# Will this change to a Trainium2 kernel pass its check?

The kernel runs 3 model parts in a row (dcn, ernie, nllbd) on the 8 cores of one Trainium2 chip. It is written with Tile and Bass and kept as a source tree under src/, which a build step joins into one file. The check builds it, runs it in the instruction-level simulator with the race detector on, and compares the outputs with a reference. The source before the change passes.

## The change

~~~diff
--- a/src/common/exchange.py
+++ b/src/common/exchange.py
@@ -41,16 +41,8 @@
         self._full(plan, len(distances) * each, [landing], late)
     def gather_half(self, *pieces, late=3000):
         each = self._each(4 * len(pieces))
-        slots = [self.free.pop(0) for p in range(4)]
-        for arm in self.tc.SwitchCoreId(POOL, n=NODE):
-            rank = arm.logical % 8
-            moves = [(2 * p + rank % 2, dst(rank // 2), src, each) for p in range(4) for dst, src in pieces]
-            routes = [Route(arm, to) for to, *_ in moves]
-            engines = share([r.mask & self.engines for r in routes], [m[3] for m in moves])
-            self.c.remote_dma_fused([r.transfer(m[1], m[2], e, slots[rank // 2]) for r, m, e in zip(routes, moves, engines)], local_sem=self.sent)
-        for p in range(4):
-            self.c.wait_inc(slots[p], len(pieces) * each, acquire=[dst(p) for dst, _ in pieces], expected_ns=late)
-        self.reads += 4 * len(pieces) * each
+        plan = lambda rank: [(2 * p + rank % 2, dst(rank // 2), src, each) for p in range(4) for dst, src in pieces]
+        self._full(plan, 4 * len(pieces) * each, [dst(p) for p in range(4) for dst, _ in pieces], late)
     def finish(self):
         self.c.wait_inc(self.sent, self.reads, block_collective=True)
     def scatter(self, plan, count, landing, late=3500):
--- a/src/common/stream.py
+++ b/src/common/stream.py
@@ -2,7 +2,7 @@
 from concourse import mybir
 from src.common.spmd import span
 SLOT = 4 * 1024
-PIECE, FAST, CALM, SLOW, SEMS = 2048, 12, 5, 3, 17
+PIECE, FAST, CALM, SLOW, SEMS = 2048, 9, 5, 3, 13
 def pieces(dst, src):
     rows, width = dst.shape[1], 2 * math.prod(dst.shape[2:])
     n = max(1, PIECE // width)
--- a/src/dcn/cross.py
+++ b/src/dcn/cross.py
@@ -12,13 +12,14 @@
         x = k[f"dcn.x{i}{'op'[peer]}"]
         project(k, self.acc, range(c.KT), [(w, 0, x, c.KT)], first=not peer, last=bool(peer))
         k.stream.release(f"dcn.c{i}.{peer}")
-    def finish(self):
+    def finish(self, seen=lambda *_: None):
         k, i, acc, nc = self.k, self.i, self.acc, self.k.nc
         first, xo = k["dcn.x0o"], k[f"dcn.x{i}o"]
         out, tmp = k.new(f"dcn.x{i + 1}o"), k.new("dcn.tmp")
         for m in range(c.KT):
             bias = k.dcn_vec.col(f"c{i}", m)
             nc.vector.scalar_tensor_tensor(tmp[:, m, :], acc(m), bias, first[:, m, :], op0=ALU.add, op1=ALU.mult)
+            seen(xo[:, m, :], tmp[:, m, :])
         nc.vector.tensor_tensor(out[:], tmp[:], xo[:], op=ALU.add)
         if i < 2:
             k.exchange.swap([(k[f"dcn.x{i + 1}p"][:], out[:])])
--- a/src/dcn/load.py
+++ b/src/dcn/load.py
@@ -14,11 +14,14 @@
     v = {n: k.ins[f"dcn_b_{n}"] for n in ("c0", "c1", "c2", "d2", "d3", "n")}
     v |= {"g": k.ins["dcn_g_n"], "d1": k.ins["dcn_b_d1"]}
     k.dcn_vec = Vectors(k, "dcn.vec", [(n, [a], a.shape[0] // 128) for n, a in v.items()], engine)
-def turn(k, h):
+def turn(k, h, banks):
     tiles, out = [k[f"dcn.n{i}"] for i in range(3)], k.new(("dcn.x0o", "dcn.x0p")[h])
-    pt = k.arena.bank(4 + h, (128, c.KT, c.ROWS), BF16, name="turn")
-    for kt in range(c.KT):
-        for t, (n, at, *_) in zip(tiles, c.row_tiles(0)):
-            k.nc.tensor.transpose(pt[:, kt, at : at + n], t[:, h, kt :: c.KT], k.ident[:n, :n])
-    (k.nc.scalar.copy if h else k.nc.vector.tensor_copy)(out[:], pt[:])
+    n = c.KT // 2
+    pts = [k.arena.bank(b, (128, n, c.ROWS), BF16, name="turn") for b in banks]
+    for t, (rows, at, *_) in zip(tiles, c.row_tiles(0)):
+        for kt in range(c.KT):
+            to = pts[kt // n][:, kt % n, at : at + rows]
+            k.nc.tensor.transpose(to, t[:, h, kt :: c.KT], k.ident[:rows, :rows])
+    for i, copy in enumerate((k.nc.vector.tensor_copy, k.nc.scalar.copy)):
+        copy(out[:, n * i : n * (i + 1)], pts[i][:])
 
--- a/src/dcn/norm.py
+++ b/src/dcn/norm.py
@@ -4,15 +4,21 @@
 ALU = mybir.AluOpType
 ACT = mybir.ActivationFunctionType
 HALVES = (slice(0, c.KT // 2), slice(c.KT // 2, c.KT))
-def center(k, bank):
-    nc, x = k.nc, k["dcn.x3o"]
-    own, send, cen, sq = (k.new("dcn." + n) for n in ("stat.o", "stat.s", "cen", "sq"))
-    ps = norms.column_sums(k, bank, [x[:]], c.ROWS)
-    nc.scalar.activation(own[:, 0, :], ps[:], ACT.Identity, scale=-1.0 / c.HALF)
-    for blocks in HALVES:
-        nc.vector.tensor_tensor(cen[:, blocks], x[:, blocks], norms.over(own[:, 0, :], c.KT // 2), op=ALU.add)
-        nc.scalar.activation(sq[:, blocks], cen[:, blocks], ACT.Square)
-    nc.scalar.activation(send[:, 0, :], ps[:], ACT.Identity, scale=1.0 / c.HALF)
+class Mean:
+    def __init__(self, k, bank):
+        self.k, self.n, self.sum = k, 0, k.arena.bank(bank, (128, c.ROWS), name="stat")
+    def add(self, *terms):
+        for x in terms:
+            self.n += 1
+            self.k.nc.tensor.matmul(self.sum[:], lhsT=self.k.ones[:], rhs=x, start=self.n == 1, stop=self.n == 2 * c.KT)
+    def center(self):
+        k, nc, x = self.k, self.k.nc, self.k["dcn.x3o"]
+        own, send, cen, sq = (k.new("dcn." + n) for n in ("stat.o", "stat.s", "cen", "sq"))
+        nc.scalar.activation(own[:, 0, :], self.sum[:], ACT.Identity, scale=-1.0 / c.HALF)
+        for blocks in HALVES:
+            nc.vector.tensor_tensor(cen[:, blocks], x[:, blocks], norms.over(own[:, 0, :], c.KT // 2), op=ALU.add)
+            nc.scalar.activation(sq[:, blocks], cen[:, blocks], ACT.Square)
+        nc.scalar.activation(send[:, 0, :], self.sum[:], ACT.Identity, scale=1.0 / c.HALF)
 def variance(k, bank):
     ps = norms.column_sums(k, bank, [k["dcn.sq"][:]], c.ROWS)
     own, send = k["dcn.stat.o"], k["dcn.stat.s"]
@@ -22,9 +28,11 @@
 def finish(k):
     nc, cen = k.nc, k["dcn.cen"]
     both, r, t = k.new("dcn.small"), k.new("dcn.r"), k.new("dcn.t")
-    nc.vector.tensor_tensor(both[:, 0:2, :], k["dcn.stat.o"][:], k["dcn.stat.p"][:], op=ALU.add)
+    own, peer = k["dcn.stat.o"], k["dcn.stat.p"]
     d, var, sq = (both[:, i, :] for i in range(3))
-    nc.vector.scalar_tensor_tensor(sq, d, 0.5, d, op0=ALU.mult, op1=ALU.mult)
+    nc.vector.tensor_tensor(d, own[:, 0, :], peer[:, 0, :], op=ALU.add)
+    nc.scalar.activation(sq, d, ACT.Square, scale=0.5**0.5)
+    nc.vector.tensor_tensor(var, own[:, 1, :], peer[:, 1, :], op=ALU.add)
     nc.vector.tensor_tensor(var, var, sq, op=ALU.add)
     norms.rstd(k, sq, var, c.EPS, scale=0.5, out=r[:])
     nc.vector.scalar_tensor_tensor(t[:], norms.over(d, c.KT), -0.5, cen[:], op0=ALU.mult, op1=ALU.add)
--- a/src/ernie/qkv.py
+++ b/src/ernie/qkv.py
@@ -10,6 +10,12 @@
     _scaled(k, 0, k["dcn.yo"][:, :, 64:])
     k.kv_acc = Accumulators(k, [KV], c.TOK, 2)
     _kv(k, 0)
+    k.square_sum = k.arena.bank(STAT, (128, c.TOK), name="stat")
+    _add(k, 0)
+def _add(k, half):
+    for i in range(half * c.KT, (half + 1) * c.KT):
+        x = k["ernie.sq"][:, i, :]
+        k.nc.tensor.matmul(k.square_sum[:], lhsT=k.ones[:], rhs=x, start=i == 0, stop=i == 2 * c.KT - 1)
 def _scaled(k, half, x):
     gx, sq = (k[n][:, half * c.KT : (half + 1) * c.KT, :] for n in ("ernie.gx", "ernie.sq"))
     norms.gain_and_square(k, x, gx, sq, k.ernie_vec.gains("g_a", half * c.KT), busy=half == 1)
@@ -29,12 +35,12 @@
     own, copies, tmp = k.new("ernie.k"), k.new("ernie.qs"), k.new("ernie.rope")
     raw = k.kv_acc.tiles[0][:, 0:1, :]
     nc.scalar.copy(copies[:, 1, 0:1], raw)
-    ps = norms.column_sums(k, STAT, [k["ernie.sq"][:]], c.TOK)
+    _add(k, 1)
     rot = turned(k, copies[:, 1, 0:1], ROT[1])
-    norms.rstd(k, r[:], ps[:], c.EPS, scale=1.0 / (2 * c.HALF), more=[(rs[:], k.root[:])])
+    norms.rstd(k, r[:], k.square_sum[:], c.EPS, scale=1.0 / (2 * c.HALF), more=[(rs[:], k.root[:])])
     ahead = _query(k, 0)
+    nc.vector.tensor_tensor(tab[:], k["ernie.tab"][:], norms.over(rs[:], 2), op=ALU.mult)
     v = values(k, r)
-    nc.vector.tensor_tensor(tab[:], k["ernie.tab"][:], norms.over(rs[:], 2), op=ALU.mult)
     rope(k, own[:], raw, rot, tmp[:, 1, :, 0:1])
     k.stream.release("ernie.kv")
     keys, all_v = k["ernie.keys"], k["ernie.v"]
--- a/src/schedule.py
+++ b/src/schedule.py
@@ -49,17 +49,17 @@
         for name in landing:
             k.new(name)
         shared = [k[n][:] for n in landing] + [k.y0[:, :], k.y1[:, :]]
+        load.vectors(k, nc.scalar)
         me, other = Core(nc.sync), Core(nc.scalar)
         x = load.tiles(k)
         load.fetch(k, x, 0, me, nc.sync)
         load.fetch(k, x, 1, other, nc.scalar)
-        load.vectors(k, nc.scalar)
         k.pipes = Pipes(tc)
         k.stream = Stream(tc, k.arena.sbuf_pool, k.arena.where["ring"], RING, nc.sync)
         dcn = dcn_plan.loads(ins, me)
         k.stream.follow(dcn)
         consts.build(k)
-        k.exchange = stack.enter_context(Exchange(tc, sems=29, shared=shared))
+        k.exchange = stack.enter_context(Exchange(tc, sems=26, shared=shared))
         norms.load_tables(k)
         stages(k, me, other)
 def stages(k, me, other):
@@ -67,6 +67,8 @@
         first_layer(k, me, other)
         early, late = ernie_config.EARLY, ernie_config.LATE
         qkv.own(k)
+        ernie_tables.build(k, 6)
+        warm.spin(k, 7, 20)
         qkv.peer(k)
         dcn_out.send(k, [4, 6, 7])
         k.nllbd_vec.cast(5)
@@ -99,10 +101,10 @@
             next(work, None)
 def first_layer(k, me, other):
     nc = k.nc
-    warm.spin(k, 7, 24)
-    load.turn(k, 0)
-    load.turn(k, 1)
-    both(cross.Layer(k, 0, [0, 1]), lambda: k.dcn_vec.cast(6))
+    warm.spin(k, 7, 28)
+    k.dcn_vec.cast(6)
+    load.turn(k, 0, [2, 3])
+    both(cross.Layer(k, 0, [0, 1]), lambda: load.turn(k, 1, [4, 5]))
     d1 = deep.First(k, [2, 3, 4, 5])
     d1.part(0)
     d1.part(1)
@@ -119,12 +121,12 @@
     k.stream.follow(ernie[3:] + nllbd[2:])
     c2 = cross.Layer(k, 2, [0, 1])
     c2.part(0)
-    ernie_tables.build(k, 6)
     c2.part(1)
-    c2.finish()
+    mean = norm.Mean(k, 2)
+    c2.finish(mean.add)
     second, h2 = deep.Own(k, "d2", k["dcn.h1o"], [4, 5], 2), k.new("dcn.h2o")
     second.product(0)
-    norm.center(k, 2)
+    mean.center()
     second.product(1)
     for bank in range(2):
         second.close(bank)
~~~

## Review

The diff moves load.vectors, k.dcn_vec.cast(6), and ernie_tables.build(k, 6), and adds a warm.spin(k, 7, 20), in src/schedule.py. In what order do the first two stand among the other stages before the change?

~~~text
$ cat -n src/schedule.py | sed -n '30,109p'
30	    "late.attn": {"early.attn", "early.mlp", "nllbd.mem", "nllbd.run"},
31	    "late.mlp": {"early.mlp", "nllbd.mem", "nllbd.run"},
32	}
33	RING = 27
34	def buffers():
35	    ring = [("ring", (128, RING * SLOT // 2), BF16, STAGES[0], STAGES[-1])]
36	    fixed = [(n, s, d, STAGES[0], STAGES[-1]) for n, s, d in consts.BUFFERS]
37	    return ring + fixed + dcn_plan.BUFFERS + ernie_plan.BUFFERS + nllbd_plan.BUFFERS
38	def shards():
39	    return dcn_config.shards() | ernie_config.shards() | nllbd_config.shards()
40	def run(tc, ins, outs):
41	    nc = tc.nc
42	    k = Kernel(tc, ins, outs)
43	    with ExitStack() as stack:
44	        k.arena = Arena(tc, STAGES, buffers(), BESIDE)
45	        k.arena.open(stack)
46	        k.y0 = nc.dram_tensor("y0_rank0", [1024, 1024], BF16)
47	        k.y1 = nc.dram_tensor("y1_rank0", [768, 1024], BF16)
48	        landing = dcn_plan.SHARED + ernie_plan.SHARED + nllbd_plan.SHARED
49	        for name in landing:
50	            k.new(name)
51	        shared = [k[n][:] for n in landing] + [k.y0[:, :], k.y1[:, :]]
52	        me, other = Core(nc.sync), Core(nc.scalar)
53	        x = load.tiles(k)
54	        load.fetch(k, x, 0, me, nc.sync)
55	        load.fetch(k, x, 1, other, nc.scalar)
56	        load.vectors(k, nc.scalar)
57	        k.pipes = Pipes(tc)
58	        k.stream = Stream(tc, k.arena.sbuf_pool, k.arena.where["ring"], RING, nc.sync)
59	        dcn = dcn_plan.loads(ins, me)
60	        k.stream.follow(dcn)
61	        consts.build(k)
62	        k.exchange = stack.enter_context(Exchange(tc, sems=29, shared=shared))
63	        norms.load_tables(k)
64	        stages(k, me, other)
65	def stages(k, me, other):
66	    with k.tc.manual_schedule(engines={ET.PE, ET.Activation, ET.DVE, ET.Pool, ET.SP}):
67	        first_layer(k, me, other)
68	        early, late = ernie_config.EARLY, ernie_config.LATE
69	        qkv.own(k)
70	        qkv.peer(k)
71	        dcn_out.send(k, [4, 6, 7])
72	        k.nllbd_vec.cast(5)
73	        nllbd_tables.mask(k)
74	        steps(k.memory, 1)
75	        work = other_work(k, late)
76	        fill = lambda gap: [work[step]() for step in FILL.get(gap, ())]
77	        front(k, early, fill)
78	        layer.run(k, [4, 5, 6, 7], fill, lambda: stored_early(k), lambda: stored_late(k, fill))
79	        k.exchange.finish()
80	FILL = {
81	    "mo": ["attend"] * 2,
82	    "x1": ["attend"] * 2,
83	    "up": ["attend"],
84	    "pp": ["attend"] * 2,
85	    "over": ["attend"] * 2 + ["own"],
86	    "softmax 0": ["peer"],
87	    "m0": ["send x1"],
88	    "y0": ["norm"],
89	    "norm c": ["up 0", "up 1"],
90	    "m1": ["join 0 1", "up 2", "up 3"],
91	    "y1": ["join 2 3", "up 4"],
92	    "norm m": ["up 5"],
93	    "hid": ["join 4 5", "down 0", "down 1"],
94	    "end": ["send pp", "add"],
95	}
96	def steps(work, n=None):
97	    for _ in work if n is None else range(n):
98	        if n is not None:
99	            next(work, None)
100	def first_layer(k, me, other):
101	    nc = k.nc
102	    warm.spin(k, 7, 24)
103	    load.turn(k, 0)
104	    load.turn(k, 1)
105	    both(cross.Layer(k, 0, [0, 1]), lambda: k.dcn_vec.cast(6))
106	    d1 = deep.First(k, [2, 3, 4, 5])
107	    d1.part(0)
108	    d1.part(1)
109	    d1.finish()
~~~

Line 105 runs cast(6) between the layer-0 halves; the diff's last hunk takes build(k, 6) from between the c2 halves, and an earlier hunk puts it after qkv.own. The diff moves both, so memory stages matter. What do lines 1-32 give as the stages and sharing?

~~~text
$ cat -n src/schedule.py | sed -n '1,32p'
1	from contextlib import ExitStack
2	from concourse import mybir
3	from src.common import consts, norms, warm
4	from src.common.arena import Arena
5	from src.common.exchange import Exchange
6	from src.common.kernel import Kernel
7	from src.common.pipeline import Pipes
8	from src.common.spmd import Core
9	from src.common.stream import CALM, SLOT, SLOW, Stream
10	from src.dcn import config as dcn_config
11	from src.dcn import cross, deep, load, norm
12	from src.dcn import out as dcn_out
13	from src.dcn import plan as dcn_plan
14	from src.ernie import attention, mlp, oproj, qkv
15	from src.ernie import config as ernie_config
16	from src.ernie import out as ernie_out
17	from src.ernie import plan as ernie_plan
18	from src.ernie import tables as ernie_tables
19	from src.nllbd import config as nllbd_config
20	from src.nllbd import inputs, layer, memory
21	from src.nllbd import plan as nllbd_plan
22	from src.nllbd import tables as nllbd_tables
23	BF16 = mybir.dt.bfloat16
24	ET = mybir.EngineType
25	STAGES = [
26	    *("dcn.load", "dcn.c0", "dcn.d1", "dcn.c1", "dcn.d2", "dcn.d3", "ernie.qkv"),
27	    *("early.attn", "early.mlp", "nllbd.mem", "nllbd.run", "late.attn", "late.mlp"),
28	]
29	BESIDE = {
30	    "late.attn": {"early.attn", "early.mlp", "nllbd.mem", "nllbd.run"},
31	    "late.mlp": {"early.mlp", "nllbd.mem", "nllbd.run"},
32	}
~~~

Lines 100-109 of src/schedule.py end inside first_layer; the diff's last hunk lies further on. What runs between c2.part(0), where build(k, 6) stood, and qkv.own(k) on line 69, and which banks are named on the way?

~~~text
$ cat -n src/schedule.py | sed -n '110,165p'
110	    ernie_tables.fetch(k, other, nc.scalar)
111	    both(cross.Layer(k, 1, [0, 1]))
112	    deep.share(k, "d2", k["dcn.h1o"], [6, 7])
113	    nllbd_tables.vectors(k, nc.scalar)
114	    nllbd_tables.fetch(k, nc.scalar)
115	    ernie, nllbd = ernie_plan.loads(k.ins, me), nllbd_plan.loads(k.ins, me)
116	    k.stream.depth = CALM
117	    k.stream.follow(nllbd[:2] + ernie[:3])
118	    k.stream.depth = SLOW
119	    k.stream.follow(ernie[3:] + nllbd[2:])
120	    c2 = cross.Layer(k, 2, [0, 1])
121	    c2.part(0)
122	    ernie_tables.build(k, 6)
123	    c2.part(1)
124	    c2.finish()
125	    second, h2 = deep.Own(k, "d2", k["dcn.h1o"], [4, 5], 2), k.new("dcn.h2o")
126	    second.product(0)
127	    norm.center(k, 2)
128	    second.product(1)
129	    for bank in range(2):
130	        second.close(bank)
131	        second.relu(bank, h2, "d2")
132	    norm.variance(k, 3)
133	    deep.share(k, "d3", h2, [6, 7])
134	    norm.finish(k)
135	    third = deep.Own(k, "d3", h2, [0, 1, 2, 3], 1, "d3", "n")
136	    for m in range(dcn_config.KT):
137	        third.product(m)
138	    for m in range(dcn_config.KT):
139	        third.close(m)
140	    norm.output(k, third.acc)
141	    k.memory = memory.run(k, [6, 7], [2, 3])
142	    steps(k.memory, 4)
143	def both(layer, between=lambda: None):
144	    layer.part(0)
145	    between()
146	    layer.part(1)
147	    layer.finish()
148	def other_work(k, part):
149	    out = oproj.Output(k, part, [0, 1])
150	    up, down = mlp.Up(k, part, [(2, 3), (0, 1)]), mlp.Down(k, part, [[0, 1, 2, 3]] * 2)
151	    def norm():
152	        norms.load_tables(k)
153	        oproj.peer(k, part, 2)
154	    def half(i):
155	        down.product(i)
156	        down.keep(i)
157	    def send():
158	        down.exchange()
159	        k.stream.release(*("ernie." + n for n in ("o", "gate", "up", "down")))
160	    def add():
161	        down.add()
162	        ernie_out.turn(k, part, [0, 1, 2, 3])
163	        k.done2 = ernie_out.send(k, part)
164	    work = {"attend": lambda: steps(k.attention, 1), "own": lambda: out.product(0), "peer": lambda: out.product(1)}
165	    work |= {"send x1": out.send, "norm": norm, "send pp": send, "add": add}
~~~

Lines 110-142 show that deep.share on banks 6 and 7 (line 133) and memory.run(k, [6, 7], [2, 3]) (line 141) stand between the old and new places of ernie_tables.build, among others. From line 122: which tiles does build read, and what does it write?

~~~text
$ cat -n src/ernie/tables.py | sed -n '1,60p'
1	import numpy as np
2	from concourse import mybir
3	from src.common.spmd import span
4	from src.common.stream import fetch as fetch_group
5	from src.common.vectors import Vectors
6	from src.ernie import config as c
7	BF16 = mybir.dt.bfloat16
8	ALU = mybir.AluOpType
9	def fetch(k, core, engine):
10	    n, tq = k.new("ernie.tab.n"), k.new("ernie.tq")
11	    moves = [
12	        (n[:, 2 * i + t, :], c.rows_of(k.ins[name], t * c.TILE, c.TILE, span(core.pair, 1)))
13	        for i, name in enumerate(("ernie_cos", "ernie_sin"))
14	        for t in range(2)
15	    ]
16	    rows = np.arange(c.HEADS * c.ROWS) % c.ROWS * c.STRIDE
17	    places = rows[None, :, None] + c.ROWS * c.STRIDE * np.arange(2) + np.arange(4)[:, None, None]
18	    table = k.nc.inline_tensor(places.astype(np.float32))
19	    moves.append((tq[:], table[span(core.pair, 1)].rearrange("o n e -> (o n) e")))
20	    fetch_group(k.tc, engine, k.tc.alloc_semaphore("ernie_tables"), moves, [n, tq])
21	    own, other = core.halves(c.HALF)
22	    items = [(n, [k.ins["ernie_" + n][span(at, c.HALF)] for at in (own, other)], c.KT) for n in ("g_a", "g_m")]
23	    k.ernie_vec = Vectors(k, "ernie.vec", items, engine)
24	def build(k, bank):
25	    nc = k.nc
26	    k.ernie_vec.cast(bank)
27	    dup, n, tab = k.new("ernie.tab.d"), k["ernie.tab.n"], k.new("ernie.tab")
28	    pairs = n[:].rearrange("p a (f o) -> p (a f) o", o=1).broadcast_to([c.TILE, 4 * c.DIM // 2, 2])
29	    nc.vector.tensor_copy(dup[:].rearrange("p a (f o) -> p (a f) o", o=2), pairs)
30	    pt = k.arena.bank(bank, (128, 4, c.TILE), BF16, name="turn")
31	    for i in range(4):
32	        nc.tensor.transpose(pt[:, i, :], dup[:, i, :], k.ident[: c.TILE, : c.TILE])
33	    nc.scalar.copy(tab[:].rearrange("p a (t n) -> p (a t) n", t=2), pt[:])
34	    rotation(k)
35	    tk, mask, tq = k.new("ernie.tk"), k.new("ernie.mask"), k["ernie.tq"]
36	    nc.gpsimd.iota(tk[:], pattern=[[1, 4], [c.STRIDE, c.KEYS]], base=0, channel_multiplier=0, allow_small_or_imprecise_dtypes=True)
37	    for e in range(2):
38	        nc.vector.tensor_scalar(mask[:, e], tk[:], tq[:, e : e + 1], c.NEG, op0=ALU.is_gt, op1=ALU.mult)
39	def rotation(k):
40	    nc, r = k.nc, k.new("ernie.turn")
41	    view = r[:].rearrange("p (f o) -> p f o", o=2)
42	    nc.gpsimd.memset(r[:], 0.0)
43	    for at, fill, base in ((0, -1.0, -1), (1, 1.0, 0)):
44	        nc.gpsimd.affine_select(
45	            out=view[:, :, at], in_=view[:, :, at], pattern=[[-2, 64]], compare_op=ALU.not_equal, fill=fill, base=base, channel_multiplier=1
46	        )
~~~

Line 26 has build call k.ernie_vec.cast(bank), and lines 27-43 allocate ernie.tab.d, ernie.tab, ernie.tk, ernie.mask and ernie.turn. The diff shows qkv.own's _scaled taking k.ernie_vec.gains, and own now precedes build. What does Vectors.gains return before cast has run, and does it wait, fail or read?

~~~text
$ cat -n src/common/vectors.py | sed -n '1,60p'
1	from concourse import mybir
2	from src.common.stream import fetch
3	class Vectors:
4	    def __init__(self, k, name, items, engine):
5	        self.k, self.at, self.groups, moves = k, {}, [], []
6	        self.raw, self.tile = k.new(name + ".raw"), k.new(name + ".cols")
7	        self.short = k.new(name + ".short") if name + ".short" in k.arena.specs else None
8	        for key, views, m in items:
9	            if not self.groups or self.groups[-1][0] != m:
10	                self.groups.append([m, 0])
11	            g = len(self.groups) - 1
12	            self.at[key] = g, self.groups[g][1]
13	            for v in views:
14	                row = self.groups[g][1]
15	                moves.append((self.rows(g)[row : row + 1], v.rearrange("(o n) -> o n", o=1)))
16	                self.groups[g][1] += 1
17	        self.first = [0]
18	        for m, rows in self.groups:
19	            self.first.append(self.first[-1] + m * even(rows))
20	        fetch(k.tc, engine, k.tc.alloc_semaphore(name.replace(".", "_")), moves, [self.raw])
21	    def rows(self, g):
22	        at = 128 * sum(m for m, _ in self.groups[:g])
23	        return self.raw[:, at : at + 128 * self.groups[g][0]]
24	    def cast(self, bank):
25	        nc, n = self.k.nc, self.first[-1]
26	        pt = self.k.arena.bank(bank, (128, n), mybir.dt.bfloat16, name="turn")
27	        for g, (m, rows) in enumerate(self.groups):
28	            for b in range(m):
29	                at = self.first[g] + b * even(rows)
30	                nc.tensor.transpose(pt[:, at : at + rows], self.rows(g)[:rows, b::m], self.k.ident[:rows, :rows])
31	        for g, (m, rows) in enumerate(self.groups):
32	            blocks = slice(self.first[g], self.first[g + 1])
33	            tiles = [t[:, blocks].rearrange("p (m r) -> p m r", m=m)[:, :, :rows] for t in (pt, self.tile, self.short) if t]
34	            for out in tiles[1:]:
35	                nc.vector.tensor_copy(out, tiles[0])
36	    def place(self, key, index):
37	        g, row = self.at[key]
38	        view, b = divmod(index, self.groups[g][0])
39	        return self.first[g] + b * even(self.groups[g][1]) + row + view
40	    def col(self, key, index=0):
41	        i = self.place(key, index)
42	        return self.tile[:, i : i + 1]
43	    def gains(self, key, first):
44	        at, step = self.place(key, first), even(self.groups[self.at[key][0]][1])
45	        tile = lambda n: self.tile if n == 1 else self.short
46	        return lambda i, n: tile(n)[:, at + step * i : at + step * (i + n - 1) + 1 : step]
47	    def seed(self, accs, *keys):
48	        nc, ident = self.k.nc, self.k.ident
49	        for m in range(accs.blocks):
50	            for i, key in enumerate(keys):
51	                g, row = self.at[key]
52	                step, n = self.groups[g]
53	                pick = ident[:n, row : row + 1].broadcast_to([n, accs.used])
54	                start = i == 0 and accs.opens_bank(m)
55	                nc.tensor.matmul(accs(m), lhsT=self.rows(g)[:n, m::step], rhs=pick, start=start, stop=False)
56	def even(n):
57	    return n + n % 2
~~~

Lines 31-35 of src/common/vectors.py, in cast, fill self.tile and self.short, and lines 43-46 return slices of them with no test that cast ran. qkv.own with _scaled from the diff therefore hinges on another cast. Which lines of src/ cast a vector, use ernie_vec or ernie.vec, or call tables.build?

~~~text
$ grep -rnE '\.cast\(|ernie_vec|ernie\.vec|tables\.build|gain_and_square|qkv\.own|ernie\.tab"|ernie\.turn|ernie\.mask|ernie\.tab\.' src
src/ernie/tables.py:10:    n, tq = k.new("ernie.tab.n"), k.new("ernie.tq")
src/ernie/tables.py:23:    k.ernie_vec = Vectors(k, "ernie.vec", items, engine)
src/ernie/tables.py:26:    k.ernie_vec.cast(bank)
src/ernie/tables.py:27:    dup, n, tab = k.new("ernie.tab.d"), k["ernie.tab.n"], k.new("ernie.tab")
src/ernie/tables.py:35:    tk, mask, tq = k.new("ernie.tk"), k.new("ernie.mask"), k["ernie.tq"]
src/ernie/tables.py:40:    nc, r = k.nc, k.new("ernie.turn")
src/ernie/plan.py:9:    ("ernie.vec.raw", (4, 512), BF16, "dcn.load", "dcn.d3"),
src/ernie/plan.py:10:    ("ernie.vec.cols", (128, 16), F32, "dcn.load", "late.mlp"),
src/ernie/plan.py:11:    ("ernie.vec.short", (128, 16), BF16, "dcn.load", "late.mlp"),
src/ernie/plan.py:12:    ("ernie.tab.n", (c.TILE, 4, c.DIM // 2), BF16, "dcn.load", "dcn.d3"),
src/ernie/plan.py:13:    ("ernie.tab.d", (c.TILE, 4, c.DIM), BF16, "dcn.load", "dcn.d3"),
src/ernie/plan.py:14:    ("ernie.tab", (128, 2, c.TOK), BF16, "dcn.load", QKV),
src/ernie/plan.py:16:    ("ernie.turn", (128, 128), BF16, "dcn.load", QKV),
src/ernie/plan.py:19:    ("ernie.mask", (128, 2, 4, c.KEYS), BF16, "dcn.load", ATTN),
src/ernie/attention.py:26:                nc.tensor.matmul(ps[:, n - 1], lhsT=k.ident[:], rhs=k["ernie.mask"][:, s % 2], start=False, stop=True)
src/ernie/qkv.py:15:    norms.gain_and_square(k, x, gx, sq, k.ernie_vec.gains("g_a", half * c.KT), busy=half == 1)
src/ernie/qkv.py:37:    nc.vector.tensor_tensor(tab[:], k["ernie.tab"][:], norms.over(rs[:], 2), op=ALU.mult)
src/ernie/qkv.py:65:        k.nc.tensor.matmul(rot[:, i, :], lhsT=k["ernie.turn"][:], rhs=copy[:, i, :], start=i == 0, stop=i == n - 1)
src/ernie/oproj.py:29:    norms.gain_and_square(k, x, gx, sq, k.ernie_vec.gains("g_m", half * c.KT))
src/schedule.py:69:        qkv.own(k)
src/schedule.py:72:        k.nllbd_vec.cast(5)
src/schedule.py:105:    both(cross.Layer(k, 0, [0, 1]), lambda: k.dcn_vec.cast(6))
src/schedule.py:122:    ernie_tables.build(k, 6)
src/common/norms.py:18:def gain_and_square(k, x, gx, sq, gain, busy=False):
~~~

The grep shows line 26 of src/ernie/tables.py as the one cast of ernie_vec, after qkv.py line 15 in the new order. src/ernie/plan.py lines 9, 12 and 13 also end ernie.vec.raw, ernie.tab.n and ernie.tab.d at dcn.d3, before ernie.qkv. Which other tiles start at ernie.qkv and end where in this plan?

~~~text
$ cat -n src/ernie/plan.py | sed -n '1,60p'
1	from concourse import mybir
2	from src.common.stream import Load, halves, packed
3	from src.common.spmd import span
4	from src.ernie import config as c
5	F32, BF16 = mybir.dt.float32, mybir.dt.bfloat16
6	BOTH = (128, 2 * c.KT, c.TOK)
7	QKV, ATTN = "ernie.qkv", "late.attn"
8	BUFFERS = [
9	    ("ernie.vec.raw", (4, 512), BF16, "dcn.load", "dcn.d3"),
10	    ("ernie.vec.cols", (128, 16), F32, "dcn.load", "late.mlp"),
11	    ("ernie.vec.short", (128, 16), BF16, "dcn.load", "late.mlp"),
12	    ("ernie.tab.n", (c.TILE, 4, c.DIM // 2), BF16, "dcn.load", "dcn.d3"),
13	    ("ernie.tab.d", (c.TILE, 4, c.DIM), BF16, "dcn.load", "dcn.d3"),
14	    ("ernie.tab", (128, 2, c.TOK), BF16, "dcn.load", QKV),
15	    ("ernie.tabr", (128, 2, c.TOK), F32, QKV, QKV),
16	    ("ernie.turn", (128, 128), BF16, "dcn.load", QKV),
17	    ("ernie.tq", (128, 2), F32, "dcn.load", "dcn.d3"),
18	    ("ernie.tk", (128, 4, c.KEYS), F32, "dcn.load", "dcn.d3"),
19	    ("ernie.mask", (128, 2, 4, c.KEYS), BF16, "dcn.load", ATTN),
20	    ("ernie.sq", BOTH, BF16, QKV, QKV),
21	    ("ernie.r", (128, c.TOK), F32, QKV, QKV),
22	    ("ernie.rs", (128, c.TOK), F32, QKV, QKV),
23	    ("ernie.gx", BOTH, BF16, QKV, QKV),
24	    ("ernie.k", (128, 1, c.TOK), BF16, QKV, "late.mlp"),
25	    ("ernie.vr", (128, c.TOK), BF16, QKV, QKV),
26	    ("ernie.vo", (c.KEYS, c.KEY_TILES, c.DIM), BF16, QKV, "late.mlp"),
27	    ("ernie.qs", (128, 2, 2, c.TOK), BF16, QKV, QKV),
28	    ("ernie.rope", (128, 2, 2, 2, c.TOK), BF16, QKV, QKV),
29	    ("ernie.keys", (128, 4, c.TOK), BF16, "dcn.load", ATTN),
30	    ("ernie.v", (128, c.KEY_TILES, c.DIM), BF16, "dcn.load", ATTN),
31	    ("ernie.q", (128, c.UNITS, c.HEADS, c.ROWS), BF16, QKV, ATTN),
32	    ("ernie.tops", (128, c.UNITS, 2), F32, QKV, ATTN),
33	]
34	SHARED = ["ernie.keys", "ernie.v"]
35	def part_buffers(part):
36	    n, tiles, name = part.n, part.units[0] // 2 + 1, part.name
37	    block = (128, c.KT, n)
38	    attn, rest = name + ".attn", name + ".mlp"
39	    own = [
40	        ("p", (128, 3, tiles, 128), BF16, attn, attn),
41	        ("pt", (128, 2, tiles, 128), BF16, attn, attn),
42	        ("work", (128, 128), F32, attn, attn),
43	        ("mo", (128, c.HEADS, n), BF16, attn, rest),
44	        ("x1", block, F32, rest, rest),
45	        ("x1o", block, BF16, rest, rest),
46	        ("gx", (128, 2 * c.KT, 2, n), BF16, rest, rest),
47	        ("sq", (128, 2 * c.KT, 2, n), BF16, rest, rest),
48	        ("r", (128, 2 * n), F32, rest, rest),
49	        ("act", (128, 2, 2, part.group, 2 * n), BF16, rest, rest),
50	        ("hid", (128, c.MT, 2 * n), BF16, rest, rest),
51	        ("part", (128, 2, 2, c.KT, n), BF16, rest, rest),
52	        ("yo", block, BF16, rest, rest),
53	        *((f"out{i}", (rows, c.HALF), BF16, rest, rest) for i, rows in enumerate(part.tiles)),
54	    ]
55	    landing = [("mp", (128, c.HEADS, n), BF16), ("x1p", (128, 3, c.KT, n), BF16), ("pp", (128, 4, c.KT, n), BF16)]
56	    own += [(s, shape, d, "dcn.load", rest) for s, shape, d in landing]
57	    return [(f"{name}.{s}", *spec) for s, *spec in own]
58	BUFFERS += part_buffers(c.EARLY) + part_buffers(c.LATE)
59	SHARED += [f"{p.name}.{s}" for p in (c.EARLY, c.LATE) for s in ("mp", "x1p", "pp")]
60	def loads(ins, core):
~~~

Lines 9, 12, 13, 17 and 18 end vec.raw, tab.n, tab.d, tq and tk at dcn.d3, while lines 15, 20-28, 31 and 32 hold tiles that start at ernie.qkv. schedule.py line 44 hands these to Arena. How does Arena place and open tiles, and does a later tile on the same bytes wait for the older?

~~~text
$ cat -n src/common/arena.py | sed -n '1,80p'
1	from concourse import bass, mybir
2	LIMIT = 207 * 1024
3	BANKS = 8
4	BANK_BYTES = 2048
5	def _size(shape, dtype):
6	    n = mybir.dt.size(dtype)
7	    for d in shape[1:]:
8	        n *= d
9	    return -(-n // 64) * 64
10	class Arena:
11	    def __init__(self, tc, stages, buffers, beside):
12	        self.tc, self.where, self.specs, self.when = tc, {}, {}, {}
13	        place = {name: i for i, name in enumerate(stages)}
14	        for name, shape, dtype, first, last in buffers:
15	            assert name not in self.specs, name
16	            self.specs[name] = (shape, dtype)
17	            used = set(stages[place[first] : place[last] + 1])
18	            self.when[name] = used, used.union(*(beside.get(s, ()) for s in used))
19	        self._place()
20	    def _meet(self, a, b):
21	        (a, near_a), (b, near_b) = self.when[a], self.when[b]
22	        return bool(a & near_b or b & near_a)
23	    def _place(self):
24	        size = {n: _size(*spec) for n, spec in self.specs.items()}
25	        for name in sorted(size, key=lambda n: (-size[n], n)):
26	            at = 0
27	            for lo, hi in sorted((self.where[o], self.where[o] + size[o]) for o in self.where if self._meet(o, name)):
28	                if at + size[name] <= lo:
29	                    break
30	                at = max(at, hi)
31	            self.where[name] = at
32	        self.top = max(self.where[n] + size[n] for n in size)
33	        assert self.top <= LIMIT, f"SBUF plan needs {self.top} bytes per partition: {sorted((-s, n) for n, s in size.items())[:50]}"
34	    def open(self, stack):
35	        self.sbuf_pool = stack.enter_context(self.tc.tile_pool(name="arena", bufs=1))
36	        self.psum_pool = stack.enter_context(self.tc.tile_pool(name="banks", bufs=1, space=bass.MemoryType.PSUM))
37	    def sb(self, name):
38	        shape, dtype = self.specs[name]
39	        return self.sbuf_pool.tile(list(shape), dtype, name=name.replace(".", "_"), offset=self.where[name])
40	    def bank(self, index, shape, dtype=mybir.dt.float32, name="acc"):
41	        assert _size(shape, dtype) <= BANK_BYTES and index < BANKS, (index, shape)
42	        return self.psum_pool.tile(list(shape), dtype, name=name, offset=index * BANK_BYTES)
~~~

Lines 23-31 and 39 of src/common/arena.py can place tiles whose stages do not meet on the same bytes, as pool tiles at fixed offsets; no wait shows there, so the library decides. From self.sbuf_pool.tile: where does lib/concourse treat releasing a tile at an overlapping offset, reading an unwritten tile, and a cycle of waits?

~~~text
$ grep -rnE 'uninit|unwritten|never written|before (any |being |it is )?writ|[Dd]eadlock|[Cc]ycle (in|of|detected)|after (it was |being )?release|overlap.*(release|tile)|not been written' lib/concourse
(library or docs, not printed)
~~~

The grep pointed to lib/concourse/tile_scheduler.py, lines 119-146, where tile_raise_deadlock calls the on_deadlock hook and then raises DeadlockException, or lets the hook's own exception through if the hook raises. From qkv.py line 15 and vectors.py line 35: what do the docs state about such a read, and about tiles at overlapping offsets?

~~~text
$ grep -rnE 'uninit|unwritten|no writer|never written|before.{0,30}(written|write)|first write|offset=|overlap.{0,60}(tile|release|wait)|release.{0,60}(overlap|last|slot)' docs
(library or docs, not printed)
~~~

The grep pointed to docs/trainium-docs/programming-models/02-tile.md lines 48-71: when a tile is placed with an offset, its first write is held until any tile whose write came earlier on those bytes has been used for the last time; no line covered a read of an unwritten tile. From that place: what happens when an old tile is used after a later tile has taken its bytes, or a tile is read before any write?

~~~text
$ cat -n docs/trainium-docs/programming-models/02-tile.md | sed -n '40,75p'
(library or docs, not printed)
~~~

Line 48 of 02-tile.md holds back the first write of a tile placed with an offset until any tile whose write came earlier on those bytes has had its last use; lines 40-75 did not show what a read before any write does. Does lib/concourse name such a read, that of qkv.py line 15 on ernie.vec.cols or short?

~~~text
$ grep -rnE '(tile|Tile|TILE).{0,60}(read|used|use).{0,30}(before|without|with no|no ).{0,30}(writ|alloc)|(read|reads).{0,25}(tile|slot).{0,40}(never|not yet|unwritten|no write|nothing wr|before)|[Rr]ead.?before.?(any.)?[Ww]rit' lib/concourse
(library or docs, not printed)
~~~

The grep printed one unrelated line, so that search settled nothing about such a read. The unwritten gains read stands on src/ lines; shared bytes of ernie.vec.raw and ernie.gx or ernie.sq stay open, since offsets were not worked out. Does the check report the unwritten read in the simulator, or does the build find a cycle first?

## Verdict

1. The change moves ernie_tables.build(k, 6) from schedule.py line 122 to a place after qkv.own(k) on line 69. 2. Line 26 of ernie/tables.py, inside build, is the one cast of ernie_vec that the grep over src/ listed. 3. Lines 31-35 of common/vectors.py, inside cast, fill ernie.vec.cols and ernie.vec.short. Lines 43-46, gains, return slices of them without a test. 4. qkv.own calls _scaled for half 0, and qkv.py line 15 hands those gains to gain_and_square. Before, build stood ahead of own under manual_schedule (line 66). Now the read stands ahead of its write, and nothing in the listings makes the read wait for that later write. This risk weighs most: the read is of unwritten SBUF. 5. Open: ernie/plan.py lines 9, 12, 13, 17 and 18 end vec.raw, tab.n, tab.d, tq and tk at dcn.d3, while build now uses them at ernie.qkv. Arena may place ernie.gx or ernie.sq on their bytes; then, by 02-tile.md line 48, a first write there would wait for the last use of whichever of them had been written earlier, and the build might stop with a deadlock. Offsets were not worked out, so this is the main rival. 6. Open, not read: the exchange with 26 semaphores and gather_half through _full, stream depth 9 with 13 semaphores, the stat tiles of Mean and of square_sum, and the turn banks. 7. Likely outcome: the build orders the kernel and the simulator reports the unwritten read.

Forecast: bad read.

## The check

~~~text
tile_stack_dcn_ernie_nllbd.py: 39 modules, 1662 lines
E   concourse.bass_interp.WorkerFailure: Worker process crashed during simulation: 1 (exit code 1), 2 (exit code 1), 5 (exit code 1), 6 (exit code 1), 7 (exit code 1), 8 (exit code 1)
E   Worker 1 raised RuntimeError: Attempt to read data for sbuf tensor ernie_vec_cols_624 (id: 57) accessed memory that's uninitialized [len(self.mem_ids) = 168]
E   caused by RuntimeError: in instruction I-1808: OpDebugInfo(OpDebugInfoData { op_name: None, tensorizer_id: None, filename: Some("tile_stack_dcn_ernie_nllbd.py"), lineno: Some(409), bass_funcname: Some("common_norms__gain_and_square"), kernel_name: Some("test_tile_stack_dcn_ernie_nllbd:timed_kernel"), 
E   (The other workers' errors are in this exception's `raised`, and on stderr.)
1 failed
~~~

## Finding the cause

The forecast of a bad read held: worker 1 read ernie_vec_cols uninitialized inside gain_and_square, and the build found no cycle. Worker 1 alone is quoted in the output shown. Which tensors and errors does check.log give for the other workers, and is any tensor but ernie_vec_cols named?

~~~text
$ grep -rnE 'uninitialized|potentially conflicting|RaceCondition|SemaphoreRace|Deadlock|deadlocked' check.log
33:RuntimeError: Attempt to read data for sbuf tensor ernie_vec_cols_624 (id: 57) accessed memory that's uninitialized [len(self.mem_ids) = 168]
51:RuntimeError: Attempt to read data for sbuf tensor ernie_vec_cols_624 (id: 57) accessed memory that's uninitialized [len(self.mem_ids) = 168]
69:RuntimeError: Attempt to read data for sbuf tensor ernie_vec_cols_624 (id: 57) accessed memory that's uninitialized [len(self.mem_ids) = 168]
87:RuntimeError: Attempt to read data for sbuf tensor ernie_vec_cols_624 (id: 57) accessed memory that's uninitialized [len(self.mem_ids) = 168]
105:RuntimeError: Attempt to read data for sbuf tensor ernie_vec_cols_624 (id: 57) accessed memory that's uninitialized [len(self.mem_ids) = 168]
123:RuntimeError: Attempt to read data for sbuf tensor ernie_vec_cols_624 (id: 57) accessed memory that's uninitialized [len(self.mem_ids) = 168]
138:E   Worker 1 raised RuntimeError: Attempt to read data for sbuf tensor ernie_vec_cols_624 (id: 57) accessed memory that's uninitialized [len(self.mem_ids) = 168]
~~~

Each of the six tracebacks in check.log names ernie_vec_cols and no other tensor stands in that list. A cast ahead of qkv.own needs a bank. From qkv.py line 15 and the diff: which banks do KV and STAT name, and what does own open and leave for peer?

~~~text
$ cat -n src/ernie/qkv.py | sed -n '1,60p'
1	from concourse import mybir
2	from src.common import norms
3	from src.common.matmul import Accumulators, blocked, project
4	from src.ernie import config as c
5	F32, BF16 = mybir.dt.float32, mybir.dt.bfloat16
6	ALU = mybir.AluOpType
7	KV, STAT, Q, ROT = 4, 5, (6, 7, 0, 1), (2, 3)
8	def own(k):
9	    k.new("ernie.gx"), k.new("ernie.sq")
10	    _scaled(k, 0, k["dcn.yo"][:, :, 64:])
11	    k.kv_acc = Accumulators(k, [KV], c.TOK, 2)
12	    _kv(k, 0)
13	    k.square_sum = k.arena.bank(STAT, (128, c.TOK), name="stat")
14	    _add(k, 0)
15	def _add(k, half):
16	    for i in range(half * c.KT, (half + 1) * c.KT):
17	        x = k["ernie.sq"][:, i, :]
18	        k.nc.tensor.matmul(k.square_sum[:], lhsT=k.ones[:], rhs=x, start=i == 0, stop=i == 2 * c.KT - 1)
19	def _scaled(k, half, x):
20	    gx, sq = (k[n][:, half * c.KT : (half + 1) * c.KT, :] for n in ("ernie.gx", "ernie.sq"))
21	    norms.gain_and_square(k, x, gx, sq, k.ernie_vec.gains("g_a", half * c.KT), busy=half == 1)
22	def _kv(k, half):
23	    w = k.stream.get("ernie.kv")[:, half].rearrange("p m k c -> p k m c")
24	    project(k, k.kv_acc, range(2), [(w, 0, k["ernie.gx"][:, half * c.KT :], c.KT)], first=half == 0, last=half == 1)
25	def _query(k, g):
26	    acc = Accumulators(k, [Q[g]], c.TOK, 2)
27	    w = [blocked(t[:]) for t in k.stream.both("ernie.q")]
28	    project(k, acc, range(2), [(w[h], 0, k["ernie.gx"][:, h * c.KT :], c.KT) for h in range(2)], column=2 * g)
29	    return acc.tiles[0][:]
30	def peer(k):
31	    nc = k.nc
32	    _scaled(k, 1, k["dcn.yp"][:])
33	    _kv(k, 1)
34	    r, rs, tab = k.new("ernie.r"), k.new("ernie.rs"), k.new("ernie.tabr")
35	    own, copies, tmp = k.new("ernie.k"), k.new("ernie.qs"), k.new("ernie.rope")
36	    raw = k.kv_acc.tiles[0][:, 0:1, :]
37	    nc.scalar.copy(copies[:, 1, 0:1], raw)
38	    _add(k, 1)
39	    rot = turned(k, copies[:, 1, 0:1], ROT[1])
40	    norms.rstd(k, r[:], k.square_sum[:], c.EPS, scale=1.0 / (2 * c.HALF), more=[(rs[:], k.root[:])])
41	    ahead = _query(k, 0)
42	    nc.vector.tensor_tensor(tab[:], k["ernie.tab"][:], norms.over(rs[:], 2), op=ALU.mult)
43	    v = values(k, r)
44	    rope(k, own[:], raw, rot, tmp[:, 1, :, 0:1])
45	    k.stream.release("ernie.kv")
46	    keys, all_v = k["ernie.keys"], k["ernie.v"]
47	    k.exchange.gather_half(
48	        (lambda pair: keys[:, pair], own[:, 0]), (lambda pair: all_v[pair * c.KEYS : (pair + 1) * c.KEYS], v[:])
49	    )
50	    q = k.new("ernie.q")
51	    for g in range(4):
52	        raw, copy = ahead, copies[:, g % 2]
53	        nc.scalar.copy(copy, raw)
54	        ahead = _query(k, g + 1) if g < 3 else None
55	        rot = turned(k, copy, ROT[g % 2])
56	        out = q[:, :, 2 * g : 2 * g + 2, :].rearrange("p s h n -> p h s n")
57	        rope(k, out, raw, rot, tmp[:, g % 2])
58	    k.stream.release("ernie.q.0", "ernie.q.1")
59	def values(k, r):
60	    raw, v = k.new("ernie.vr"), k.new("ernie.vo")
~~~

Line 7 puts KV on bank 4 and STAT on bank 5, so own leaves bank 6 alone; line 21 hands over the gains before build's cast. gather_half on lines 47-49 lies after the failed read and the diff rewrote it onto _full. How does _full take semaphores and count arrivals?

~~~text
$ cat -n src/common/exchange.py | sed -n '1,80p'
1	from concourse import mybir
2	from src.common.routes import ENGINES, NODE, Route, engines_in, share
3	CHIP = [list(range(8))]
4	POOL = [mybir.EngineType.Pool]
5	WIDE = 0xFFFF
6	class Exchange:
7	    def __init__(self, tc, sems, shared):
8	        self.tc, self.engines = tc, WIDE
9	        self.guard = tc.collective(replica_groups=CHIP, sems=sems, shared_outs=shared)
10	    def __enter__(self):
11	        self.c = self.guard.__enter__()
12	        self.sent, *self.free = self.c.sems
13	        self.reads = 0
14	        return self
15	    def __exit__(self, *args):
16	        return self.guard.__exit__(*args)
17	    def _send(self, slot, plan, done=None):
18	        for arm in self.tc.SwitchCoreId(POOL, n=NODE):
19	            moves = plan(arm.logical % 8)
20	            if not moves:
21	                continue
22	            routes = [Route(arm, to) for to, *_ in moves]
23	            scale = 2 if any(len(engines_in(r.mask)) < ENGINES for r in routes) and len({m[0] for m in moves}) == 1 else 1
24	            engines = share([r.mask & self.engines for r in routes], [m[3] // scale for m in moves])
25	            transfers = [r.transfer(m[1], m[2], e, slot) for r, m, e in zip(routes, moves, engines)]
26	            self.c.remote_dma_fused(transfers, local_sem=done)
27	    def _full(self, plan, used, landing, late):
28	        slot = self.free.pop(0)
29	        self._send(slot, plan, self.sent)
30	        self.c.wait_inc(slot, used, acquire=landing, expected_ns=late)
31	        self.reads += used
32	    def _each(self, n):
33	        return len(engines_in(self.engines)) // n
34	    def swap(self, pairs, late=3000):
35	        each = self._each(len(pairs))
36	        plan = lambda rank: [(rank ^ 1, dst, src, each) for dst, src in pairs]
37	        self._full(plan, each * len(pairs), [d for d, _ in pairs], late)
38	    def die(self, landing, source, distances, late=3000):
39	        each, first = self._each(len(distances)), distances[0]
40	        plan = lambda rank: [(rank ^ q, landing[:, q - first], source(rank, q), each) for q in distances]
41	        self._full(plan, len(distances) * each, [landing], late)
42	    def gather_half(self, *pieces, late=3000):
43	        each = self._each(4 * len(pieces))
44	        plan = lambda rank: [(2 * p + rank % 2, dst(rank // 2), src, each) for p in range(4) for dst, src in pieces]
45	        self._full(plan, 4 * len(pieces) * each, [dst(p) for p in range(4) for dst, _ in pieces], late)
46	    def finish(self):
47	        self.c.wait_inc(self.sent, self.reads, block_collective=True)
48	    def scatter(self, plan, count, landing, late=3500):
49	        slot = self.free.pop(0)
50	        self._send(slot, plan)
51	        self.c.wait_inc(slot, count, acquire=landing, expected_ns=late)
52	    def to_rank0(self, pieces):
53	        slot, total = self.free.pop(0), 0
54	        for rank in range(8):
55	            total += sum(s for *_, s in pieces(rank)) // (1 if rank < 4 else 2)
56	        self._send(slot, lambda rank: [(0, dst, src, s) for dst, src, s in pieces(rank)])
57	        return slot, total
58	    def on_rank0(self, waits, engine_types, body):
59	        for arm in self.tc.SwitchCoreId(POOL + engine_types, n=NODE):
60	            if arm.logical % 8 == 0:
61	                for slot, total, buf in waits:
62	                    self.c.wait_inc(slot, total, acquire=[buf])
63	                body()
64	    def gather_all(self, dst, src, late=3500):
65	        self._broadcast(dst, src, late, repeat="R p f -> S p R f")
66	    def turn_all(self, dst, src, late=3500):
67	        self._broadcast(dst, src, late, rearrange="R p S f -> S p R f")
68	    def _broadcast(self, dst, src, late, **pattern):
69	        slot = self.free.pop(0)
70	        inc = self.c.remote_dma_broadcast_einops(dst, src, remote_sem=slot, local_sem=self.sent, **pattern)
71	        self.c.wait_inc(slot, inc, acquire=[dst], expected_ns=late)
72	        self.reads += self.tc.nc.gpsimd.remote_dma_broadcast_local_sem_inc
~~~

Lines 27-31 and 42-45 show one slot taken per gather, with used equal to 4 times the pieces times each, so the rewritten gather_half counts alike. The cure left is the cast. With cast(6) back between the c2 halves and the rest of build left after qkv.own, does the check pass?

The message names ernie_vec_cols, read uninitialized in gain_and_square. qkv.own reaches it through _scaled, line 21 of src/ernie/qkv.py, which passes k.ernie_vec.gains("g_a", 0). Those slices come from lines 43-46 of src/common/vectors.py. Lines 31-35 there, in cast, write the tile, and the one call for ernie_vec is line 26 of src/ernie/tables.py, inside build. The last hunk of src/schedule.py took build(k, 6) out from between the c2 halves, and an earlier hunk put it behind qkv.own. The gains are thus read before any write in program order. ernie.tab and ernie.turn are read in peer, after build, so the cast is the part of build that own needs.

~~~diff
--- a/src/ernie/tables.py
+++ b/src/ernie/tables.py
@@ -23,7 +23,6 @@
     k.ernie_vec = Vectors(k, "ernie.vec", items, engine)
 def build(k, bank):
     nc = k.nc
-    k.ernie_vec.cast(bank)
     dup, n, tab = k.new("ernie.tab.d"), k["ernie.tab.n"], k.new("ernie.tab")
     pairs = n[:].rearrange("p a (f o) -> p (a f) o", o=1).broadcast_to([c.TILE, 4 * c.DIM // 2, 2])
     nc.vector.tensor_copy(dup[:].rearrange("p a (f o) -> p (a f) o", o=2), pairs)
--- a/src/schedule.py
+++ b/src/schedule.py
@@ -121,6 +121,7 @@
     k.stream.follow(ernie[3:] + nllbd[2:])
     c2 = cross.Layer(k, 2, [0, 1])
     c2.part(0)
+    k.ernie_vec.cast(6)
     c2.part(1)
     mean = norm.Mean(k, 2)
     c2.finish(mean.add)
~~~

The build likely orders the kernel again, since the cast returns to its former place and bank and the other tables stay where this build accepted them. The gains are then written before qkv.own, and the check likely passes; a further fault behind the first read remains possible.

~~~text
tile_stack_dcn_ernie_nllbd.py: 39 modules, 1662 lines
Relative error of output 0 in the simulator: 4.449e-03
Relative error of output 1 in the simulator: 5.387e-03
Relative error of output 2 in the simulator: 6.326e-03
1 passed
~~~

The fix was run again with one part left out at a time (lines of the changed kernel):
- src/ernie/tables.py:26: not needed, the check passes without it.
- src/schedule.py:124: needed, the last part left.

What is left of the fix, which passes:

~~~diff
--- a/src/schedule.py
+++ b/src/schedule.py
@@ -121,6 +121,7 @@
     k.stream.follow(ernie[3:] + nllbd[2:])
     c2 = cross.Layer(k, 2, [0, 1])
     c2.part(0)
+    k.ernie_vec.cast(6)
     c2.part(1)
     mean = norm.Mean(k, 2)
     c2.finish(mean.add)
~~~

## Why

The change to src/schedule.py moved ernie_tables.build(k, 6) from between the c2 halves to a place after qkv.own(k). Line 26 of src/ernie/tables.py, inside build, was the one cast of ernie_vec in the changed source, and cast fills ernie.vec.cols and ernie.vec.short. qkv.own passes the g_a gains to gain_and_square through _scaled, so their read stood ahead of that cast. The check reported ernie_vec_cols read uninitialized in gain_and_square. The runs isolate this: adding k.ernie_vec.cast(6) between the c2 halves was enough to pass, with build left after qkv.own and its own cast left in place.

Read before the verdict: src/schedule.py:30-109, src/schedule.py:1-32, src/schedule.py:110-165, src/ernie/tables.py:1-60, src/common/vectors.py:1-60, src/ernie/plan.py:1-60, src/common/arena.py:1-80, docs/trainium-docs/programming-models/02-tile.md:40-75.
